# Will this change to a Trainium2 kernel pass its check?

The kernel runs 3 model parts in a row (whispe, codegen350, persimmon) on the 8 cores of one Trainium2 chip. It is written with Tile and Bass and kept as a source tree under src/, which a build step joins into one file. The check builds it, runs it in the instruction-level simulator with the race detector on, and compares the outputs with a reference. The source before the change passes.

## The change

~~~diff
--- a/src/codegen350/attend.py
+++ b/src/codegen350/attend.py
@@ -1,14 +1,14 @@
 from src.codegen350.config import TOKENS
 from src.common.attention import CHUNK, Attention
 from src.common.types import ALU
-BANKS = {"s": (2, 3), "st": (4, 5), "av": 6, "row": 7}
+BANKS = {"s": (2, 3), "st": (4, 5), "av": 6, "row": 6}
 def prepare(k):
     for x in "qkv":
         k.take(f"c.{x}")
     k.live["c.p"] = None
     k.live["c.att"] = Attention(k, "c", TOKENS, True, BANKS)
     k["c.att"].prepare()
-def maxima(k, c):
+def maxima(k, c, fill):
     a = k["c.att"]
     for name in ("c.p", "c.mix"):
         if k.live.get(name) is None:
@@ -17,8 +17,10 @@
     for i in (2 * c, 2 * c + 1):
         for h in range(2):
             a.scores(i, h)
+        fill()
     a.max_row(c)
-def run(k, c):
+    fill()
+def run(k, c, fill):
     a = k["c.att"]
     def emit(h, mixed, rec):
         out = k["c.mix"][64 * h : 64 * h + 64, CHUNK * c : CHUNK * (c + 1)]
@@ -26,5 +28,7 @@
     for pair in range(c + 1):
         for h in range(2):
             a.weights(c, h, pair)
+            fill()
     a.values(c, emit)
+    fill()
 
--- a/src/codegen350/ffn_up.py
+++ b/src/codegen350/ffn_up.py
@@ -1,15 +1,15 @@
 from src.codegen350.config import HIDDEN
-from src.common.ffn import up
+from src.common.ffn import Up
 from src.common.landing import hidden
 from src.common.params import tall_columns
 from src.common.types import ACT
 def load(k):
     tall_columns(k, "c.bup", k.ins["codegen350_b_up"], HIDDEN // 128)
-def run(k, rows, bank):
+def start(k, rows, bank):
     if "c.hid" not in k.live:
         k.take("c.hid")
     def emit(m, out, pre):
         k.nc.scalar.activation(out=out, in_=pre, func=ACT.Gelu_apprx_tanh, bias=k["c.bup"][:, m : m + 1])
     positions = k["c.hid"][:, :, 8 * rows.start : 8 * rows.stop]
-    return up(k, "c_up", hidden(k, "e.h0", 64)[:, :, :, rows], k["c.wup"], positions, bank, 4, emit, later=True)
+    return Up(k, "c_up", hidden(k, "e.h0", 64)[:, :, :, rows], k["c.wup"], positions, bank, 4, emit)
 
--- a/src/codegen350/norm_in.py
+++ b/src/codegen350/norm_in.py
@@ -1,13 +1,13 @@
 from src.codegen350.config import MINE
 from src.common.landing import hidden
-from src.common.norms import normalize
+from src.common.norms import RowNorm
 from src.common.params import columns
 from src.common.transpose import BLOCKS, turn_rows
 def load(k, group):
     columns(k, "c.ga", k.ins["codegen350_g_a"], BLOCKS, group)
     columns(k, "c.ba", k.ins["codegen350_b_a"], BLOCKS, group)
 def norm(k):
-    normalize(k, k.take("c.z"), k["w.total0"], MINE)
+    RowNorm(k, k["w.total0"], MINE).write(k.take("c.z"))
 def send(k, bank):
     own, to = k.take("c.hl"), hidden(k, "e.h0", 64)
     turn_rows(k, "c_turn", bank, own, k["c.z"], MINE, lambda half: k.exchange.gather_blocks(to, own[:], half))
--- a/src/codegen350/plan.py
+++ b/src/codegen350/plan.py
@@ -17,8 +17,8 @@
     Buffer("c.sin", (128, 512), BF16, "start", "c.qkv"),
 ]
 WORK = [
-    Buffer("c.angle", (128, 2, 4, 16), BF16, "start", "w.out"),
-    Buffer("c.wide", (128, 2, 4, 128), BF16, "w.out", "w.out"),
+    Buffer("c.angle", (128, 2, 4, 16), BF16, "start", "w.down"),
+    Buffer("c.wide", (128, 2, 4, 128), BF16, "w.down", "w.down"),
     Buffer("c.z", (64, 1024), BF16, "c.norm", "c.norm"),
     Buffer("c.hl", (128, 8, 64), BF16, "c.norm", "c.attend"),
     Buffer("c.raw", (128, 3, 512), BF16, "c.qkv", "c.qkv"),
--- a/src/codegen350/qkv.py
+++ b/src/codegen350/qkv.py
@@ -4,7 +4,8 @@
 from src.common.landing import hidden
 from src.common.types import PARTS, SLICE
 def project(k, bank):
-    nc, h, scratch, raw = k.nc, hidden(k, "e.h0", 64), k.take("c.turn"), k.take("c.raw")
+    nc, h, raw = k.nc, hidden(k, "e.h0", 64), k.take("c.raw")
+    k.take("c.turn")
     ps = [k.banks.f32(f"c_{x}", bank + i) for i, x in enumerate("qkv")]
     for kb in range(8):
         k.live["c.arrived"] = scale_block(k, h, kb, k["c.ga"], k["c.ba"])
@@ -17,8 +18,11 @@
             nc.vector.tensor_copy(out=own, in_=got)
         else:
             nc.scalar.copy(out=own, in_=got)
-        if x != "v":
-            turn(k, raw[:, i, :], (scratch[:, 2 * i, :], scratch[:, 2 * i + 1, :]), k[f"c.{x}"], bank - 2 + i)
+def turns(k, bank, between):
+    raw, scratch = k["c.raw"], k["c.turn"]
+    for i, x in enumerate("qk"):
+        turn(k, raw[:, i, :], (scratch[:, 2 * i, :], scratch[:, 2 * i + 1, :]), k[f"c.{x}"], bank + i)
+        between()
 def values(k, bank):
     nc, vt, v = k.nc, k.banks.bf16("c_vt", bank, [PARTS, TILES, PARTS]), k["c.v"]
     for j in range(TILES):
--- a/src/common/ffn.py
+++ b/src/common/ffn.py
@@ -4,32 +4,40 @@
     return k.nc.vector.tensor_scalar(
         out=at, in0=at, scalar1=gain[:, kb : kb + 1], scalar2=bias[:, kb : kb + 1], op0=ALU.mult, op1=ALU.add
     )
-def up(k, name, h, w, hid, bank, group, emit, before=None, later=False):
-    stores = []
-    blocks, rows = h.shape[2], h.shape[3]
-    n = 8 * rows
-    per = 512 // n
-    for first in range(0, hid.shape[1], group):
-        ps = k.banks.f32(name, bank + first // per, group // per)
-        at = [ps[:, i // per, n * (i % per) : n * (i % per + 1)] for i in range(group)]
-        for kb in range(blocks):
-            if before and first == 0:
-                before(kb)
-            for i, m in enumerate(range(first, first + group)):
-                k.nc.tensor.matmul(
-                    at[i], lhsT=w[:, kb, PARTS * m : PARTS * (m + 1)], rhs=h[:, :, kb, :],
-                    start=kb == 0 and i % per == 0, stop=kb == blocks - 1, skip_group_check=per > 1,
-                )
-        for i, m in enumerate(range(first, first + group)):
-            own = hid[:, m, :].rearrange("p (j s t) -> p s j t", s=8, t=SLICE)
-            stores.append((m, own, at[i].rearrange("p (s j t) -> p s j t", s=8, t=SLICE)))
-        if not later:
-            while stores:
-                emit(*stores.pop(0))
-    def store():
-        for one in stores:
-            emit(*one)
-    return store
+class Up:
+    def __init__(self, k, name, h, w, hid, bank, group, emit, before=None):
+        self.k, self.name, self.h, self.w, self.hid = k, name, h, w, hid
+        self.bank, self.group, self.emit, self.before = bank, group, emit, before
+        self.ready, self.products = [], self._products()
+    def _products(self):
+        k, h, n, group = self.k, self.h, 8 * self.h.shape[3], self.group
+        per = 512 // n
+        blocks = h.shape[2]
+        for first in range(0, self.hid.shape[1], group):
+            ps = k.banks.f32(self.name, self.bank + first // per, group // per)
+            at = [ps[:, i // per, n * (i % per) : n * (i % per + 1)] for i in range(group)]
+            for kb in range(blocks):
+                if self.before and first == 0:
+                    self.before(kb)
+                for i, m in enumerate(range(first, first + group)):
+                    k.nc.tensor.matmul(
+                        at[i], lhsT=self.w[:, kb, PARTS * m : PARTS * (m + 1)], rhs=h[:, :, kb, :],
+                        start=kb == 0 and i % per == 0, stop=kb == blocks - 1, skip_group_check=per > 1,
+                    )
+                    yield
+            self.ready += [(m, at[m - first]) for m in range(first, first + group)]
+    def step(self, count):
+        for _ in range(count):
+            next(self.products, None)
+    def store(self):
+        split = "p (s j t) -> p s j t"
+        while self.ready:
+            m, pre = self.ready.pop(0)
+            self.emit(m, self.hid[:, m, :].rearrange("p (j s t) -> p s j t", s=8, t=SLICE), pre.rearrange(split, s=8, t=SLICE))
+    def run(self):
+        for _ in self.products:
+            self.store()
+        self.store()
 def down_tile(k, name, bank, pairs, j, out):
     for n in range(out.shape[1] // 512):
         ps, at = k.banks.f32(name, bank + n), slice(512 * n, 512 * (n + 1))
--- a/src/common/norms.py
+++ b/src/common/norms.py
@@ -30,18 +30,19 @@
     k.nc.vector.tensor_scalar(
         out=z[rows, :], in0=x[rows, :], scalar1=mv[rows, i, 0:1], scalar2=rstd[rows, i : i + 1], op0=ALU.subtract, op1=ALU.mult
     )
-def normalize(k, z, ps, rows):
-    nc = k.nc
-    mv = moments(k, [ps[:].rearrange("p a b -> p (a b)")], rows)
-    rstd = inverse_deviation(k, mv, rows)
-    shift = k.small.tile([PARTS, 1], F32, name="ln_shift")
-    nc.vector.scalar_tensor_tensor(
-        out=shift[rows, :], in0=mv[rows, 0, 0:1], scalar=-1.0, in1=rstd[rows, :], op0=ALU.mult, op1=ALU.mult
-    )
-    nc.vector.tensor_scalar(
-        out=z[rows, :CHUNK], in0=ps[rows, 0, :], scalar1=mv[rows, 0, 0:1], scalar2=rstd[rows, :], op0=ALU.subtract, op1=ALU.mult
-    )
-    nc.scalar.activation(out=z[rows, CHUNK:], in_=ps[rows, 1, :], func=ACT.Identity, bias=shift[rows, :], scale=rstd[rows, :])
+class RowNorm:
+    def __init__(self, k, ps, rows):
+        self.k, self.ps, self.rows = k, ps, rows
+        self.mv = moments(k, [ps[:].rearrange("p a b -> p (a b)")], rows)
+        self.rstd = inverse_deviation(k, self.mv, rows)
+    def write(self, z):
+        k, ps, rows, mean, rstd = self.k, self.ps, self.rows, self.mv[self.rows, 0, 0:1], self.rstd[self.rows, :]
+        shift = k.small.tile([PARTS, 1], F32, name="ln_shift")
+        k.nc.vector.scalar_tensor_tensor(out=shift[rows, :], in0=mean, scalar=-1.0, in1=rstd, op0=ALU.mult, op1=ALU.mult)
+        k.nc.vector.tensor_scalar(
+            out=z[rows, :CHUNK], in0=ps[rows, 0, :], scalar1=mean, scalar2=rstd, op0=ALU.subtract, op1=ALU.mult
+        )
+        k.nc.scalar.activation(out=z[rows, CHUNK:], in_=ps[rows, 1, :], func=ACT.Identity, bias=shift[rows, :], scale=rstd)
 def gain_bias(k, out, turned, gain, bias, engine):
     if engine == "act":
         k.nc.scalar.activation(out=out, in_=turned, func=ACT.Identity, bias=bias, scale=gain)
--- a/src/persimmon/norm_in.py
+++ b/src/persimmon/norm_in.py
@@ -1,5 +1,5 @@
 from src.common.landing import hidden
-from src.common.norms import normalize
+from src.common.norms import RowNorm
 from src.common.transpose import BLOCKS, turn_rows
 from src.common.types import BF16, PARTS
 from src.persimmon.config import ROWS
@@ -8,7 +8,7 @@
         t = k.live[f"p.{x}m"] = k.small.tile([PARTS, 2, BLOCKS], BF16, name=f"p_{x}m", bufs=1)
         k.nc.sync.dma_start(out=t[:], in_=k.ins[f"persimmon_{x}_m"].rearrange("(h p k) -> p h k", h=2, k=BLOCKS))
 def norm(k):
-    normalize(k, k.take("p.z"), k[f"c.total{ROWS.start}"], ROWS)
+    RowNorm(k, k[f"c.total{ROWS.start}"], ROWS).write(k.take("p.z"))
 def send(k, bank):
     own, to = k.take("p.zl"), hidden(k, "e.h1", 32)
     turn_rows(k, "p_turn", bank, own, k["p.z"], ROWS, lambda half: k.exchange.gather_blocks(to, own[:], half))
--- a/src/schedule.py
+++ b/src/schedule.py
@@ -58,50 +58,59 @@
     k.consts.selectors()
     w_out.prepare(k)
     w_out.project(k, w.LEAD, 2)
-    warm(k, 7, 10)
-    w_out.norm(k, w.LEAD)
+    warm(k, 7, 12)
+    w_out.measure(k, w.LEAD)
     w_out.send(k, w.LEAD, 4, "e.h0", "w.hl0")
+    w_out.keep(k, w.LEAD)
     w_out.project(k, w.TRAIL, 0)
-    warm(k, 7, 10)
-    w_out.norm(k, w.TRAIL)
-    w_out.send(k, w.TRAIL, 4, "e.h1", "w.hl1")
+    warm(k, 7, 14)
+    w_out.measure(k, w.TRAIL)
+    w_up.start(k, w.LEAD, "e.h0", 4, 2).run()
+    w_out.send(k, w.TRAIL, 2, "e.h1", "w.hl1")
+    w_out.keep(k, w.TRAIL)
+    k.stream.run_behind(p_plan.DOWN_LOADS[:2], k["w.arrived0"])
+    w_down.run(k, LEAD, (2, 4, 6, 2), lambda j: j != 0 and w_down.send(k, 0 if j == 1 else j, j + 1))
     c_rotary.tables(k)
-    w_up.run(k, w.LEAD, "e.h0", 4, 2)
-    k.stream.run_behind(p_plan.DOWN_LOADS[:2], k["w.arrived0"])
-    w_down.run(k, LEAD, (0, 2, 4, 6), lambda j: j != 0 and w_down.send(k, 0 if j == 1 else j, j + 1))
-    w_up.run(k, w.TRAIL, "e.h1", 0, 4, later=True)()
+    trail = w_up.start(k, w.TRAIL, "e.h1", 0, 4)
+    trail.run()
     k.nc.scalar.preload_act_table_set(EXP_SET)
     k.take_rows("w.y", w.MINE)
     w_hand.total(k, w.LEAD, LEAD, 2)
     c_norm.norm(k)
     w_down.run(k, TRAIL, (4, 6), lambda j: None)
     c_norm.send(k, 0)
-    w_down.send(k, 4, 6)
     w_hand.store(k, w.LEAD)
     c_attend.prepare(k)
     k.take_rows("c.y", c.MINE.stop)
-    warm(k, 7, 16)
+    warm(k, 7, 24)
     c_qkv.project(k, 4)
-    store_lead = c_up.run(k, c.LEAD, 0)
-    c_qkv.values(k, 7)
-    c_attend.maxima(k, 1)
-    c_attend.run(k, 1)
-    store_lead()
-    c_down.run(k, C_LEAD, (4, 6))
+    w_down.send(k, 4, 6)
+    lead = c_up.start(k, c.LEAD, 0)
+    lead.step(4)
+    c_qkv.turns(k, 2, lambda: lead.step(10))
+    c_qkv.values(k, 4)
+    fill = lambda: warm(k, 7, 2)
+    c_attend.maxima(k, 1, lambda: lead.step(4))
+    lead.step(32)
+    c_attend.run(k, 1, fill)
+    warm(k, 7, 5)
+    lead.store()
+    c_down.run(k, C_LEAD, (4, 2))
     w_hand.total(k, w.TRAIL, TRAIL, 0)
     w_hand.store(k, w.TRAIL)
+    k.nc.scalar.preload_act_table_set(EXP_SET)
+    c_attend.maxima(k, 0, fill)
+    c_attend.run(k, 0, fill)
+    c_hand.total(k, c.LEAD, C_LEAD, 0)
+    p_norm.norm(k)
+    trail = c_up.start(k, c.TRAIL, 2)
+    trail.step(32)
+    p_norm.send(k, 4)
     w_hand.to_rank0(k, w.LEAD, LEAD)
     w_hand.to_rank0(k, w.TRAIL, TRAIL)
-    k.nc.scalar.preload_act_table_set(EXP_SET)
-    c_attend.maxima(k, 0)
-    c_attend.run(k, 0)
-    c_hand.total(k, c.LEAD, C_LEAD, 0)
-    p_norm.norm(k)
-    store_trail = c_up.run(k, c.TRAIL, 2)
-    p_norm.send(k, 4)
     c_hand.store(k, c.LEAD)
-    store_trail()
-    c_down.run(k, C_TRAIL, (4, 6))
+    trail.store()
+    c_down.run(k, C_TRAIL, (4, 2))
     p_up.prepare(k)
     p_up.run(k, (0,))
     k.stream.run_behind(p_plan.DOWN_LOADS[2:], k["p.arrived"])
--- a/src/whispe/ffn_up.py
+++ b/src/whispe/ffn_up.py
@@ -1,11 +1,11 @@
-from src.common.ffn import scale_block, up
+from src.common.ffn import Up, scale_block
 from src.common.landing import hidden
 from src.common.params import tall_columns
 from src.common.types import ACT
 from src.whispe.config import HIDDEN
 def load(k):
     tall_columns(k, "w.bup", k.ins["whispe_b_up"], HIDDEN // 128)
-def run(k, rows, landing, bank, group, later=False):
+def start(k, rows, landing, bank, group):
     if "w.hid" not in k.live:
         k.take("w.hid")
     h = hidden(k, landing, rows.stop - rows.start)
@@ -14,5 +14,5 @@
     def before(kb):
         k.live[f"w.arrived{rows.start}"] = scale_block(k, h, kb, k["w.gm"], k["w.bm"])
     positions = k["w.hid"][:, :, 8 * rows.start : 8 * rows.stop]
-    return up(k, "w_up", h, k["w.wup"], positions, bank, group, emit, before, later)
+    return Up(k, "w_up", h, k["w.wup"], positions, bank, group, emit, before)
 
--- a/src/whispe/out_proj.py
+++ b/src/whispe/out_proj.py
@@ -1,5 +1,5 @@
 from src.common.landing import hidden, mixed
-from src.common.norms import normalize
+from src.common.norms import RowNorm
 from src.common.params import add_row, columns, row
 from src.common.transpose import BLOCKS, turn_rows
 from src.common.types import ALU
@@ -21,12 +21,14 @@
         nc.tensor.matmul(out, lhsT=k.consts.ident[:, rows], rhs=k["w.xl"][:, cols], start=False, stop=False)
         for r in range(8):
             nc.tensor.matmul(out, lhsT=mixg[:, r, :], rhs=wo[:, r, cols], start=False, stop=r == 7)
-def norm(k, rows):
-    normalize(k, k["w.z"], k[f"w.sum{rows.start}"], rows)
+def measure(k, rows):
+    k.live[f"w.norm{rows.start}"] = RowNorm(k, k[f"w.sum{rows.start}"], rows)
 def send(k, rows, bank, landing, hl):
-    own, ps = k.take(hl), k[f"w.sum{rows.start}"][rows].rearrange("p a b -> p (a b)")
-    to = hidden(k, landing, rows.stop - rows.start)
+    k[f"w.norm{rows.start}"].write(k["w.z"])
+    own, to = k.take(hl), hidden(k, landing, rows.stop - rows.start)
     turn_rows(k, "w_turn2", bank, own, k["w.z"], rows, lambda half: k.exchange.gather_blocks(to, own[:], half))
+def keep(k, rows):
+    ps = k[f"w.sum{rows.start}"][rows].rearrange("p a b -> p (a b)")
     k.nc.scalar.copy(out=k["w.hi"][rows, :], in_=ps)
     k.nc.vector.tensor_tensor(out=k["w.lo"][rows, :], in0=ps, in1=k["w.hi"][rows, :], op=ALU.subtract)
 
~~~

## Review

The change reorders src/schedule.py, moves PSUM bank numbers, extends the life of c.angle to w.down and moves c.wide from w.out to w.down in plan.py and turns up() into a stepped class. What are the spans of the codegen350 buffers?

~~~text
$ cat -n src/codegen350/plan.py | sed -n '1,42p'
1	from src.common.arena import Buffer
2	from src.common.stream import Load, blocked, tall, whole
3	from src.common.types import AXES, BF16
4	SHARDS = {
5	    "codegen350_w_q": (None, AXES), "codegen350_w_k": (None, AXES), "codegen350_w_v": (None, AXES),
6	    "codegen350_w_o": (AXES, None), "codegen350_w_up": (None, AXES), "codegen350_b_up": (AXES,),
7	    "codegen350_w_down": (AXES, None),
8	}
9	WEIGHTS = [
10	    Buffer("c.wq", (128, 8, 128), BF16, "start", "c.qkv"),
11	    Buffer("c.wk", (128, 8, 128), BF16, "start", "c.qkv"),
12	    Buffer("c.wv", (128, 8, 128), BF16, "start", "c.qkv"),
13	    Buffer("c.wo", (128, 1024), BF16, "start", "c.late"),
14	    Buffer("c.wup", (128, 8, 512), BF16, "start", "c.late"),
15	    Buffer("c.wdn", (128, 4, 1024), BF16, "start", "c.late"),
16	    Buffer("c.cos", (128, 512), BF16, "start", "c.qkv"),
17	    Buffer("c.sin", (128, 512), BF16, "start", "c.qkv"),
18	]
19	WORK = [
20	    Buffer("c.angle", (128, 2, 4, 16), BF16, "start", "w.out"),
21	    Buffer("c.wide", (128, 2, 4, 128), BF16, "w.out", "w.out"),
22	    Buffer("c.z", (64, 1024), BF16, "c.norm", "c.norm"),
23	    Buffer("c.hl", (128, 8, 64), BF16, "c.norm", "c.attend"),
24	    Buffer("c.raw", (128, 3, 512), BF16, "c.qkv", "c.qkv"),
25	    Buffer("c.turn", (128, 4, 512), BF16, "c.qkv", "c.qkv"),
26	    Buffer("c.q", (128, 2, 512), BF16, "w.late", "c.late"),
27	    Buffer("c.k", (128, 2, 512), BF16, "w.late", "c.late"),
28	    Buffer("c.v", (128, 2, 4, 128), BF16, "w.late", "c.late"),
29	    Buffer("c.p", (128, 2, 2, 4, 256), BF16, "c.attend", "c.late"),
30	    Buffer("c.mix", (128, 512), BF16, "c.attend", "c.late"),
31	    Buffer("c.hid", (128, 4, 512), BF16, "c.up", "c.late"),
32	    Buffer("c.part", (128, 4, 1024), BF16, "c.down", "c.late"),
33	    Buffer("c.y", (128, 1024), BF16, "w.late", "p.finish"),
34	]
35	LOADS = [
36	    Load("c.wq", whole, blocked("codegen350_w_q")),
37	    Load("c.wk", whole, blocked("codegen350_w_k")),
38	    Load("c.wv", whole, blocked("codegen350_w_v")),
39	    Load("c.wup", whole, blocked("codegen350_w_up")),
40	    Load("c.wo", whole, lambda ins: ins["codegen350_w_o"][:, :]),
41	    Load("c.wdn", whole, tall("codegen350_w_down")),
42	]
~~~

The plan lines showed c.wide and c.angle ending at w.out, c.raw and c.turn at c.qkv, c.hid from c.up. Open hazards: c.hid taken before turns reads c.raw, bank 6 shared by av and row. How does attention.py use BANKS av and row?

~~~text
$ cat -n src/common/attention.py | sed -n '1,80p'
1	from src.common.types import ACT, ALU, AXIS, BF16, F32, PARTS
2	HEAD = 64
3	SCALE = 0.125
4	CHUNK = 256
5	class Attention:
6	    def __init__(self, k, tag, tokens, causal, banks):
7	        self.k, self.tag, self.tokens, self.causal, self.banks = k, tag, tokens, causal, dict(banks)
8	        self.q, self.kk, self.v, self.p = (k[f"{tag}.{x}"] for x in "qkvp")
9	        self.wide = 2 if tokens > 512 else 1
10	        self.turns = {"s": 0, "st": 0}
11	        self.nmax = {}
12	    def _next(self, ring):
13	        at = self.turns[ring]
14	        self.turns[ring] += 1
15	        return self.banks[ring][at % len(self.banks[ring])]
16	    def keys(self, c):
17	        return 2 * c + 2 if self.causal else self.tokens // PARTS
18	    def scores(self, i, h):
19	        k, nc = self.k, self.k.nc
20	        c, n = i // 2, self.tokens // self.wide
21	        if c not in self.nmax:
22	            self.nmax[c] = k.small.tile([PARTS, 2, 2], BF16, name=f"{self.tag}_nmax{c}", bufs=1)
23	        ps = k.banks.f32(f"{self.tag}_s", self._next("s"), self.wide)
24	        tile = slice(i * PARTS, (i + 1) * PARTS)
25	        live = min(n, PARTS * (i + 1)) if self.causal else n
26	        for b in range(self.wide):
27	            keys = slice(b * n, b * n + live)
28	            nc.tensor.matmul(ps[:, b, :live], lhsT=self.q[:, h, tile], rhs=self.kk[:, h, keys], start=True, stop=not self.causal)
29	        if self.causal:
30	            nc.tensor.matmul(ps[:, 0, tile], lhsT=k.consts.ident[:], rhs=k["k.mask_q"][:], start=False, stop=True)
31	        out = self.nmax[c][:, h, i % 2 : i % 2 + 1]
32	        nc.vector.tensor_reduce(out=out, in_=ps[:, :, :live], axis=AXIS.XY, op=ALU.max, negate=True)
33	    def max_row(self, c):
34	        k, at = self.k, slice(c * CHUNK, (c + 1) * CHUNK)
35	        ps = k.banks.f32(f"{self.tag}_row", self.banks["row"])
36	        rows = ps[HEAD : HEAD + 1, 0, :].rearrange("p (h n) -> p h n", h=2)
37	        for h in range(2):
38	            for i in range(2):
39	                out = rows[:, h, i * PARTS : (i + 1) * PARTS]
40	                k.nc.tensor.matmul(out, lhsT=self.nmax[c][:, h, i : i + 1], rhs=k.consts.ident[:], start=True, stop=True)
41	        k.nc.vector.tensor_copy(out=self.q[HEAD : HEAD + 1, :, at], in_=rows)
42	    def weights(self, c, h, pair):
43	        k, nc = self.k, self.k.nc
44	        ps = k.banks.f32(f"{self.tag}_st", self._next("st"))
45	        for n in range(2):
46	            i = 2 * pair + n
47	            lo = PARTS if self.causal and i == 2 * c + 1 else 0
48	            masked = self.causal and i >= 2 * c
49	            tile, at = slice(i * PARTS, (i + 1) * PARTS), ps[:, 0, CHUNK * n + lo : CHUNK * (n + 1)]
50	            queries = slice(c * CHUNK + lo, (c + 1) * CHUNK)
51	            nc.tensor.matmul(at, lhsT=self.kk[:, h, tile], rhs=self.q[:, h, queries], start=True, stop=not masked)
52	            if masked:
53	                nc.tensor.matmul(at[:, :PARTS], lhsT=k.consts.ident[:], rhs=k["k.mask_k"][:], start=False, stop=True)
54	        out = self.p[:, c % 2, h, 2 * pair : 2 * pair + 2, :].rearrange("p a n -> p (a n)")
55	        cut = CHUNK + PARTS if self.causal and pair == c else None
56	        if cut:
57	            nc.scalar.activation(out=out[:, :CHUNK], in_=ps[:, 0, :CHUNK], func=ACT.Exp, scale=SCALE)
58	            nc.scalar.activation(out=out[:, cut:], in_=ps[:, 0, cut:], func=ACT.Exp, scale=SCALE)
59	        else:
60	            nc.scalar.activation(out=out, in_=ps[:, 0, :], func=ACT.Exp, scale=SCALE)
61	    def values(self, c, emit):
62	        k, nc, last = self.k, self.k.nc, self.keys(c) - 1
63	        ps = k.banks.f32(f"{self.tag}_av", self.banks["av"])
64	        out = ps[:, 0, :].rearrange("p (h n) -> p h n", h=2)
65	        rec = k.small.tile([PARTS, CHUNK], F32, name=f"{self.tag}_rec")
66	        for h in range(2):
67	            for i in range(last + 1):
68	                lo = PARTS if self.causal and i == last else 0
69	                nc.tensor.matmul(
70	                    out[:, h, lo:], lhsT=self.v[:, h, i, :], rhs=self.p[:, c % 2, h, i, lo:], start=i == 0, stop=i == last
71	                )
72	        for h in range(2):
73	            mine, other = slice(HEAD * h, HEAD * h + HEAD), slice(HEAD - HEAD * h, PARTS - HEAD * h)
74	            nc.scalar.activation(out=rec[mine, :], in_=out[other, h, :], func=ACT.Ln)
75	        nc.scalar.activation(out=rec[:], in_=rec[:], func=ACT.Exp, scale=-1.0)
76	        for h in range(2):
77	            mine = slice(HEAD * h, HEAD * h + HEAD)
78	            emit(h, out[mine, h, :], rec[mine, :])
79	    def prepare(self):
80	        nc = self.k.nc
~~~

Row becomes bank 6, where av already is: for the same chunk, lines 35 to 41 finish row before values at line 63 takes av. A new hazard: Up adds to ready only on a next past the last yield, and trail.step(32) may equal the matmul count. What h, group and emit does c_up pass?

~~~text
$ cat -n src/codegen350/ffn_up.py | sed -n '1,14p'
1	from src.codegen350.config import HIDDEN
2	from src.common.ffn import up
3	from src.common.landing import hidden
4	from src.common.params import tall_columns
5	from src.common.types import ACT
6	def load(k):
7	    tall_columns(k, "c.bup", k.ins["codegen350_b_up"], HIDDEN // 128)
8	def run(k, rows, bank):
9	    if "c.hid" not in k.live:
10	        k.take("c.hid")
11	    def emit(m, out, pre):
12	        k.nc.scalar.activation(out=out, in_=pre, func=ACT.Gelu_apprx_tanh, bias=k["c.bup"][:, m : m + 1])
13	    positions = k["c.hid"][:, :, 8 * rows.start : 8 * rows.stop]
14	    return up(k, "c_up", hidden(k, "e.h0", 64)[:, :, :, rows], k["c.wup"], positions, bank, 4, emit, later=True)
~~~

c_up passes hidden(k, e.h0, 64) cut by rows, with group 4, if the diff's context holds. The block count of h decides 32 against the number of yields. What axes and sizes does hidden in src/common/landing.py give?

~~~text
$ cat -n src/common/landing.py | sed -n '1,22p'
1	from src.common.arena import Buffer
2	from src.common.types import BF16
3	BUFFERS = [
4	    Buffer("e.mix", (128, 768), BF16, "start", "end"),
5	    Buffer("e.h0", (128, 4096), BF16, "start", "end"),
6	    Buffer("e.h1", (128, 2048), BF16, "start", "end"),
7	    Buffer("e.got", (128, 6144), BF16, "start", "end"),
8	]
9	BOXES = {"e.rows0": (8, 96, 1024), "e.rows1": (8, 64, 1024), "e.rows2": (8, 32, 2048)}
10	SENDS = 28
11	def allocate(k):
12	    for b in BUFFERS:
13	        k.take(b.name)
14	    for name, shape in BOXES.items():
15	        k.live[name] = k.nc.dram_tensor(name.replace(".", "_"), list(shape), BF16, addr_space="Shared")
16	    return [k[b.name][:] for b in BUFFERS] + [k[name][:, :, :] for name in BOXES]
17	def mixed(k, lo, hi):
18	    return k["e.mix"][:, 8 * lo : 8 * hi].rearrange("p (r c) -> p r c", r=8)
19	def hidden(k, name, rows):
20	    return k[name][:, : 64 * rows].rearrange("p (r b c) -> p r b c", r=8, b=8)
21	def partial(k, name, at, width):
22	    return k[name][:, at : at + width]
~~~

The row slices are needed for n and the hid columns of LEAD and TRAIL. What values do LEAD, TRAIL, MINE, HIDDEN and the row constants take in the config files?

~~~text
$ grep -rnE '^(LEAD|TRAIL|MINE|ROWS|HIDDEN|TOKENS|TILES|ROWS_SHAPE|PARTS|SLICE|CHUNK)\b.*=|slice\([0-9]|c\.hid|w\.hid' src
src/schedule.py:31:LEAD, TRAIL = range(4), range(4, 6)
src/common/params.py:2:ROWS = {
src/common/params.py:5:ROWS_SHAPE = (65, 2048)
src/common/finish.py:8:        wide = slice(512 * n, 512 * (n + 1))
src/common/attention.py:4:CHUNK = 256
src/common/ffn.py:35:        ps, at = k.banks.f32(name, bank + n), slice(512 * n, 512 * (n + 1))
src/common/types.py:7:PARTS = 128
src/common/types.py:10:SLICE = 16
src/common/norms.py:3:CHUNK = 512
src/whispe/ffn_down.py:6:    pairs = [(k["w.hid"][:, m, :], k["w.wdn"][:, m, :]) for m in range(4)]
src/whispe/ffn_up.py:9:    if "w.hid" not in k.live:
src/whispe/ffn_up.py:10:        k.take("w.hid")
src/whispe/ffn_up.py:16:    positions = k["w.hid"][:, :, 8 * rows.start : 8 * rows.stop]
src/whispe/config.py:1:TOKENS = 768
src/whispe/config.py:2:TILES = TOKENS // 128
src/whispe/config.py:3:HIDDEN = 512
src/whispe/config.py:4:LEAD = slice(0, 64)
src/whispe/config.py:5:TRAIL = slice(64, 96)
src/whispe/config.py:6:MINE = 96
src/whispe/norm_in.py:7:ALL = slice(0, PARTS)
src/whispe/plan.py:32:    Buffer("w.hid", (128, 4, 768), BF16, "w.up", "w.late"),
src/whispe/out_proj.py:19:        cols, out = slice(512 * half, 512 * (half + 1)), ps[rows, half, :]
src/whispe/attend.py:49:    some(0, slice(0, 2))
src/whispe/attend.py:51:        some(c, slice(2, 6))
src/whispe/attend.py:54:            some(c + 1, slice(0, 2))
src/whispe/qkv.py:29:        add_row(k, out, "w.bv", slice(0, PARTS), start=True, stop=False)
src/whispe/qkv.py:33:    at = slice(2 * third, 2 * third + 2)
src/persimmon/down.py:8:            cols = slice(1024 * half, 1024 * (half + 1))
src/persimmon/config.py:1:TOKENS = 256
src/persimmon/config.py:2:TILES = TOKENS // 128
src/persimmon/config.py:5:HIDDEN = 1024
src/persimmon/config.py:7:ROWS = slice(32, 64)
src/persimmon/finish.py:10:        cols, ps = slice(1024 * half, 1024 * (half + 1)), k.banks.f32("p_sum", 4 + 2 * half, 2)
src/persimmon/finish.py:19:        collect(k, box[:, :, cols], y[ROWS, cols], slice(0, 32), k.outs[2][:, cols], 0, TILES)
src/codegen350/down.py:7:    pairs = [(k["c.mix"], k["c.wo"])] + [(k["c.hid"][:, m, :], k["c.wdn"][:, m, :]) for m in range(4)]
src/codegen350/ffn_up.py:9:    if "c.hid" not in k.live:
src/codegen350/ffn_up.py:10:        k.take("c.hid")
src/codegen350/ffn_up.py:13:    positions = k["c.hid"][:, :, 8 * rows.start : 8 * rows.stop]
src/codegen350/config.py:1:TOKENS = 512
src/codegen350/config.py:2:TILES = TOKENS // 128
(46 lines in all)
~~~

hidden has 8 ranks and 8 blocks (landing.py line 20), c.hid has 4 column blocks (plan.py line 31), group 4: 8 times 4 is 32 yields, so step(32) stops before ready is filled. src/codegen350/down.py line 7 names c.hid as an operand of pairs. Which lines of the library speak of memory read without initialization?

~~~text
$ grep -rnE '(uninitiali[sz]ed|UninitializedRead|unwritten (byte|SBUF|element)|never[- ]written|stale_read|read_before_write|wrong tensor|different tensor|owned by)' lib/concourse
(library or docs, not printed)
~~~

bass_interp_rust.pyi lines 453 to 465 say the check is on by default and raises for unwritten or another tensor's bytes; a build refusal is not yet excluded. Whether the unwritten columns of c.hid are truly read depends on the down tile loop. What do src/codegen350/down.py lines 1 to 10 multiply and send?

~~~text
$ cat -n src/codegen350/down.py | sed -n '1,10p'
1	from src.common.ffn import down_tile
2	from src.common.finish import send_partial
3	def run(k, tiles, banks):
4	    if "c.part" not in k.live:
5	        k.take("c.part")
6	    part = k["c.part"]
7	    pairs = [(k["c.mix"], k["c.wo"])] + [(k["c.hid"][:, m, :], k["c.wdn"][:, m, :]) for m in range(4)]
8	    for n, j in enumerate(tiles):
9	        down_tile(k, "c_down", banks[n], pairs, j, part[:, j, :])
10	        send_partial(k, k["e.got"][:, 1024 * j : 1024 * (j + 1)], part[:, j, :])
~~~

down.py line 7 names c.hid as an operand of pairs. The function that slices it is down_tile in src/common/ffn.py, seen in the diff only in part. Which columns does it read per tile j?

~~~text
$ cat -n src/common/ffn.py | sed -n '1,43p'
1	from src.common.types import ALU, PARTS, SLICE
2	def scale_block(k, h, kb, gain, bias):
3	    at = h[:, :, kb, :]
4	    return k.nc.vector.tensor_scalar(
5	        out=at, in0=at, scalar1=gain[:, kb : kb + 1], scalar2=bias[:, kb : kb + 1], op0=ALU.mult, op1=ALU.add
6	    )
7	def up(k, name, h, w, hid, bank, group, emit, before=None, later=False):
8	    stores = []
9	    blocks, rows = h.shape[2], h.shape[3]
10	    n = 8 * rows
11	    per = 512 // n
12	    for first in range(0, hid.shape[1], group):
13	        ps = k.banks.f32(name, bank + first // per, group // per)
14	        at = [ps[:, i // per, n * (i % per) : n * (i % per + 1)] for i in range(group)]
15	        for kb in range(blocks):
16	            if before and first == 0:
17	                before(kb)
18	            for i, m in enumerate(range(first, first + group)):
19	                k.nc.tensor.matmul(
20	                    at[i], lhsT=w[:, kb, PARTS * m : PARTS * (m + 1)], rhs=h[:, :, kb, :],
21	                    start=kb == 0 and i % per == 0, stop=kb == blocks - 1, skip_group_check=per > 1,
22	                )
23	        for i, m in enumerate(range(first, first + group)):
24	            own = hid[:, m, :].rearrange("p (j s t) -> p s j t", s=8, t=SLICE)
25	            stores.append((m, own, at[i].rearrange("p (s j t) -> p s j t", s=8, t=SLICE)))
26	        if not later:
27	            while stores:
28	                emit(*stores.pop(0))
29	    def store():
30	        for one in stores:
31	            emit(*one)
32	    return store
33	def down_tile(k, name, bank, pairs, j, out):
34	    for n in range(out.shape[1] // 512):
35	        ps, at = k.banks.f32(name, bank + n), slice(512 * n, 512 * (n + 1))
36	        for i, (left, right) in enumerate(pairs):
37	            k.nc.tensor.matmul(
38	                ps[:, 0, :], lhsT=left[:, PARTS * j : PARTS * (j + 1)], rhs=right[:, at], start=i == 0, stop=i == len(pairs) - 1
39	            )
40	        if n % 2:
41	            k.nc.scalar.copy(out=out[:, at], in_=ps[:, 0, :])
42	        else:
43	            k.nc.vector.tensor_copy(out=out[:, at], in_=ps[:, 0, :])
~~~

ffn.py shows the sliced read of each pair. The positions c.TRAIL and c.LEAD decide which columns go unwritten, and the earlier grep was cut off before them. What are the values in src/codegen350/config.py?

~~~text
$ cat -n src/codegen350/config.py | sed -n '1,7p'
1	TOKENS = 512
2	TILES = TOKENS // 128
3	MINE = slice(0, 64)
4	LEAD = slice(32, 64)
5	TRAIL = slice(0, 32)
6	HIDDEN = 512
7	ROTARY = 16
~~~

config.py puts c.TRAIL at 0 to 32, so c.hid columns 0 to 256 are the ones at stake, and down_tile lines 36 to 38 read them for j 0 and 1. The pages may hold a build-time rule for reads of parts of a tile with no writer. Which lines in docs/trainium-docs/programming-models speak of offset=, of released tiles or of overlap?

~~~text
$ grep -rnE '(offset=|[Rr]eleas|overlap).*(tile|raise|refus|deadlock|wait)' docs/trainium-docs/programming-models
(library or docs, not printed)
~~~

For tiles placed with offset=, docs/trainium-docs/programming-models/02-tile.md line 48 speaks of waits that Tile adds. What does that page say of the first write, of reads and of use after an overlapping tile?

~~~text
$ cat -n docs/trainium-docs/programming-models/02-tile.md | sed -n '46,66p'
(library or docs, not printed)
~~~

Line 48 says that, where tiles placed with offset= overlap, Tile holds back the first write to a tile until previously written tiles that share its bytes are used for the last time, and nothing there speaks of unwritten reads. The outcome of the c.hid read rests on the simulator's check. What exactly does the stub in bass_interp_rust.pyi say about unwritten reads around lines 450 to 470?

~~~text
$ cat -n lib/concourse/bass_interp_rust.pyi | sed -n '448,470p'
(library or docs, not printed)
~~~

The last lines showed a simulator check, on by default, under which a read of unwritten bytes or of another tensor's bytes raises. Nothing read shows a build-time refusal of unwritten reads, so that stays open. The run is to show whether the read of c.hid columns 0 to 255 raises.

## Verdict

1. The change turns up() into class Up, whose generator yields after each matmul and fills ready only after the loop.
2. landing.py line 20 gives 8 blocks; plan.py line 31 gives 4 column blocks of c.hid, which make one group of 4: 8 x 4 = 32 yields. The 33rd next fills ready.
3. Lead: 4 + 2 x 10 + 3 x 4 = 36 nexts (and step(32) after), so lead.store() emits. Whispe uses run(), which exhausts the generator.
4. Trail: trail.step(32) stops at the 32nd yield. ready is empty, so trail.store() writes nothing. Before, up() recorded its stores unconditionally (ffn.py lines 23 to 25).
5. c.TRAIL is 0 to 32, so c.hid columns 0 to 255 stay unwritten. down.py line 7 and ffn.py lines 36 to 38 read them as lhsT for j 0 and 1.
6. bass_interp_rust.pyi lines 461 to 463: with the check on, as it is by default, such a read raises, for unwritten bytes or another tensor's. No build rule against it was found in 02-tile.md lines 48 to 65; that remains likely, not proved.
7. Others: row at attention.py line 41 is copied out before av at line 63, both in bank 6. Lead's banks 0 and 1 avoid turns (2, 3), values (4), attention (2 to 6) and warm (7). Where tiles placed with offset= overlap, Tile holds back the first write to a tile until previously written tiles that share its bytes are used for the last time (02-tile.md line 48). The cross-core order of the moved exchanges was not fully traced, and weighs less.

Forecast: bad read.

## The check

~~~text
tile_stack_whispe_codegen350_persimmon.py: 41 modules, 1229 lines
E   concourse.bass_interp.WorkerFailure: Worker process crashed during simulation: 1 (exit code 1), 3 (exit code 1), 4 (exit code 1), 5 (exit code 1), 6 (exit code 1), 7 (exit code 1), 8 (exit code 1)
E   Worker 1 raised RuntimeError: Attempt to read data for sbuf tensor c_hid_1228 (id: 106) accessed memory that's potentially conflicting with
E     - w_wup_172 (debug: Some(OpDebugInfo(OpDebugInfoData { op_name: None, tensorizer_id: None, filename: Some("tile_stack_whispe_codegen350_persimmon.py"), lineno: Some(45), bass_funcname: Some("common_arena__Arena.take"), kernel_name: Some("test_tile_stack_whispe_codegen350_persimmon:timed_kernel"), 
E    [len(self.mem_ids) = 126]
E   caused by RuntimeError: in instruction I-3024: OpDebugInfo(OpDebugInfoData { op_name: None, tensorizer_id: None, filename: Some("tile_stack_whispe_codegen350_persimmon.py"), lineno: Some(471), bass_funcname: Some("common_ffn__down_tile"), kernel_name: Some("test_tile_stack_whispe_codegen350_persimmon:timed_kernel"), 
E   (The other workers' errors are in this exception's `raised`, and on stderr.)
1 failed
~~~

## Finding the cause

The run named c_hid_1228 against w_wup_172, read in down_tile, as the trace expected. The patch is to have ready filled once the last matmul has been issued. Which steps and stores of Up, with which counts, stand in src/ now?

~~~text
$ grep -rnE '\.step\(|\.store\(\)|\.run\(\)|yield|\.ready|Up\(|class Up' src
src/schedule.py:68:    w_up.start(k, w.LEAD, "e.h0", 4, 2).run()
src/schedule.py:75:    trail.run()
src/schedule.py:89:    lead.step(4)
src/schedule.py:90:    c_qkv.turns(k, 2, lambda: lead.step(10))
src/schedule.py:93:    c_attend.maxima(k, 1, lambda: lead.step(4))
src/schedule.py:94:    lead.step(32)
src/schedule.py:97:    lead.store()
src/schedule.py:107:    trail.step(32)
src/schedule.py:112:    trail.store()
src/common/ffn.py:7:class Up:
src/common/ffn.py:11:        self.ready, self.products = [], self._products()
src/common/ffn.py:27:                    yield
src/common/ffn.py:28:            self.ready += [(m, at[m - first]) for m in range(first, first + group)]
src/common/ffn.py:34:        while self.ready:
src/common/ffn.py:35:            m, pre = self.ready.pop(0)
src/common/ffn.py:39:            self.store()
src/common/ffn.py:40:        self.store()
src/whispe/ffn_up.py:17:    return Up(k, "w_up", h, k["w.wup"], positions, bank, group, emit, before)
src/whispe/attend.py:34:            yield
src/codegen350/ffn_up.py:14:    return Up(k, "c_up", hidden(k, "e.h0", 64)[:, :, :, rows], k["c.wup"], positions, bank, 4, emit)
~~~

The callers' counts are printed above. How does the changed file read around the yield and the ready line?

~~~text
$ cat -n src/common/ffn.py | sed -n '1,51p'
1	from src.common.types import ALU, PARTS, SLICE
2	def scale_block(k, h, kb, gain, bias):
3	    at = h[:, :, kb, :]
4	    return k.nc.vector.tensor_scalar(
5	        out=at, in0=at, scalar1=gain[:, kb : kb + 1], scalar2=bias[:, kb : kb + 1], op0=ALU.mult, op1=ALU.add
6	    )
7	class Up:
8	    def __init__(self, k, name, h, w, hid, bank, group, emit, before=None):
9	        self.k, self.name, self.h, self.w, self.hid = k, name, h, w, hid
10	        self.bank, self.group, self.emit, self.before = bank, group, emit, before
11	        self.ready, self.products = [], self._products()
12	    def _products(self):
13	        k, h, n, group = self.k, self.h, 8 * self.h.shape[3], self.group
14	        per = 512 // n
15	        blocks = h.shape[2]
16	        for first in range(0, self.hid.shape[1], group):
17	            ps = k.banks.f32(self.name, self.bank + first // per, group // per)
18	            at = [ps[:, i // per, n * (i % per) : n * (i % per + 1)] for i in range(group)]
19	            for kb in range(blocks):
20	                if self.before and first == 0:
21	                    self.before(kb)
22	                for i, m in enumerate(range(first, first + group)):
23	                    k.nc.tensor.matmul(
24	                        at[i], lhsT=self.w[:, kb, PARTS * m : PARTS * (m + 1)], rhs=h[:, :, kb, :],
25	                        start=kb == 0 and i % per == 0, stop=kb == blocks - 1, skip_group_check=per > 1,
26	                    )
27	                    yield
28	            self.ready += [(m, at[m - first]) for m in range(first, first + group)]
29	    def step(self, count):
30	        for _ in range(count):
31	            next(self.products, None)
32	    def store(self):
33	        split = "p (s j t) -> p s j t"
34	        while self.ready:
35	            m, pre = self.ready.pop(0)
36	            self.emit(m, self.hid[:, m, :].rearrange("p (j s t) -> p s j t", s=8, t=SLICE), pre.rearrange(split, s=8, t=SLICE))
37	    def run(self):
38	        for _ in self.products:
39	            self.store()
40	        self.store()
41	def down_tile(k, name, bank, pairs, j, out):
42	    for n in range(out.shape[1] // 512):
43	        ps, at = k.banks.f32(name, bank + n), slice(512 * n, 512 * (n + 1))
44	        for i, (left, right) in enumerate(pairs):
45	            k.nc.tensor.matmul(
46	                ps[:, 0, :], lhsT=left[:, PARTS * j : PARTS * (j + 1)], rhs=right[:, at], start=i == 0, stop=i == len(pairs) - 1
47	            )
48	        if n % 2:
49	            k.nc.scalar.copy(out=out[:, at], in_=ps[:, 0, :])
50	        else:
51	            k.nc.vector.tensor_copy(out=out[:, at], in_=ps[:, 0, :])
~~~

The grep over src/ showed step(32) at schedule.py line 107 as the trail's single advance before store at line 112, and ffn.py lines 27 and 28 put ready behind the yield. Does the kernel pass when ready is filled before the last yield of a group?

The message names a read of c_hid by down_tile that found bytes of w_wup, the earlier tile on those bytes. In src/common/ffn.py line 27 yields after each matmul, and line 28 fills ready only when the generator is advanced once more. c_up has 8 blocks and one group of 4, so 8 x 4 = 32 yields. The lead gets 4 + 2 x 10 + 3 x 4 = 36 advances at src/schedule.py lines 89 to 93, then step(32) at line 94, so its store works. The trail gets 32 at line 107, stops at the last yield, and ready is still empty at line 112: store emits no Gelu. c.hid columns 0 to 255 stay unwritten, and c_down.run for C_TRAIL reads them. Schedule line 107 with ffn.py line 28 set it off.

~~~diff
--- a/src/common/ffn.py
+++ b/src/common/ffn.py
@@ -24,8 +24,9 @@
                         at[i], lhsT=self.w[:, kb, PARTS * m : PARTS * (m + 1)], rhs=h[:, :, kb, :],
                         start=kb == 0 and i % per == 0, stop=kb == blocks - 1, skip_group_check=per > 1,
                     )
+                    if kb == blocks - 1 and i == group - 1:
+                        self.ready += [(one, at[one - first]) for one in range(first, first + group)]
                     yield
-            self.ready += [(m, at[m - first]) for m in range(first, first + group)]
     def step(self, count):
         for _ in range(count):
             next(self.products, None)
~~~

The trail's 32nd advance fills ready, trail.store() writes c.hid columns 0 to 255, and the read in down_tile should find its own tensor. The check likely passes; a later fault hidden behind this one remains possible.

~~~text
tile_stack_whispe_codegen350_persimmon.py: 41 modules, 1230 lines
Relative error of output 0 in the simulator: 3.464e-03
Relative error of output 1 in the simulator: 4.919e-03
Relative error of output 2 in the simulator: 5.699e-03
1 passed
~~~

The fix was run again with one part left out at a time (lines of the changed kernel):
- src/common/ffn.py:27: needed; without it: E   AssertionError: Releasing unallocated Tile BassTileRelease(name='I-2127', opcode='TileRelease', engine=EngineType.SP, debug=OpDebugInfo(op_name=None, tensorizer_id=None, filename='
- src/common/ffn.py:28: not needed, the check passes without it.

What is left of the fix, which passes:

~~~diff
--- a/src/common/ffn.py
+++ b/src/common/ffn.py
@@ -24,6 +24,8 @@
                         at[i], lhsT=self.w[:, kb, PARTS * m : PARTS * (m + 1)], rhs=h[:, :, kb, :],
                         start=kb == 0 and i % per == 0, stop=kb == blocks - 1, skip_group_check=per > 1,
                     )
+                    if kb == blocks - 1 and i == group - 1:
+                        self.ready += [(one, at[one - first]) for one in range(first, first + group)]
                     yield
             self.ready += [(m, at[m - first]) for m in range(first, first + group)]
     def step(self, count):
~~~

## Why

In src/common/ffn.py the changed Up yields after each matmul and fills ready after the loop over blocks. The c_up product has 8 blocks and one group of 4, hence 32 yields. In src/schedule.py trail.step(32) stops at the last yield with ready still empty, so trail.store() emits nothing. Columns 0 to 255 of c.hid stay unwritten, and down_tile reads them for C_TRAIL; the failed run names c_hid_1228 against w_wup_172 there. With ready also filled before the group's last yield, and nothing else altered, the run passes. To carry away: the trail's c.hid columns were written where its results were recorded before the store call, in up() before it returned or ahead of the last yield, and not where recording needed a 33rd advance and only 32 came.

Read before the verdict: src/codegen350/plan.py:1-42, src/common/attention.py:1-80, src/codegen350/ffn_up.py:1-14, src/common/landing.py:1-22, src/codegen350/down.py:1-10, src/common/ffn.py:1-43, src/codegen350/config.py:1-7, docs/trainium-docs/programming-models/02-tile.md:46-66, lib/concourse/bass_interp_rust.pyi:448-470.
